# Will this change to a Trainium2 kernel pass its check?

The kernel runs 3 model parts in a row (switch, bloom560, glmedge) on the 8 cores of one Trainium2 chip. It is written with Tile and Bass and kept as a source tree under src/, which a build step joins into one file. The check builds it, runs it in the instruction-level simulator with the race detector on, and compares the outputs with a reference. The source before the change passes.

## The change

~~~diff
--- a/src/bloom/inputs.py
+++ b/src/bloom/inputs.py
@@ -1,13 +1,12 @@
 from src.bloom.config import D, KQ, MASKED, NEW, SPAN, TAIL
 from src.common.kinds import ALU, F32, P, bcast, rows
-from src.common.linear import accumulate
-from src.common.stream import Load, matrix, on_all_partitions
+from src.common.linear import accumulate, evacuate
+from src.common.stream import Load, matrix
 BL_LOADS = [
     Load("bl_wo", "experts", matrix("bloom560_w_o"), 4),
     Load("bl_up", "experts", matrix("bloom560_w_up"), 2),
-    Load("bl_bo", "bl.qkv", on_all_partitions("bloom560_b_o", D), 1),
-    Load("bl_bdown", "bl.qkv", on_all_partitions("bloom560_b_down", D), 1),
-    Load("bl_down", "bl.qkv", matrix("bloom560_w_down"), 4),
+    Load("bl_down", "bl.qkv", matrix("bloom560_w_down"), 4, (0, 12)),
+    Load("bl_down", "bl.proj", matrix("bloom560_w_down"), 4, (12, 16)),
 ]
 def clear_folded(env, b):
     for key, slot in (("tail", "bl_tail"), ("ga", "bl_ga"), ("ba", "bl_ba")):
@@ -27,6 +26,18 @@
         v = b[name]
         load(f"bloom560_{name[0]}_a", 1, v[:, 0, :], v[:, 1, :])
     env.w.group([tail] + [b[n] for n in ("wq", "wk", "wv", "ga", "ba")], dmas)
+def load_rows(env, b):
+    b["rows"] = env.sb("bl_rows")
+    env.w.group([b["rows"]], [(b["rows"][0:1, i, :], rows(env.ins[f"bloom560_b_{name}"], 0, [[D, 1], [1, D]]))
+                              for i, name in enumerate(("o", "down"))])
+def spread_rows(env, b):
+    for i, name in enumerate(("bo", "bdown")):
+        b[name] = env.sb("bl_" + name)
+        for n, on in ((0, "act"), (1, "dve")):
+            part = slice(n * 512, (n + 1) * 512)
+            ps = env.ps("low", [P, 512], F32)
+            accumulate(env, ps[:], [(env.consts.ones[0:1, :], b["rows"][0:1, i, part])])
+            evacuate(env, b[name][:, part], ps[:], on)
 def fold(env, b):
     nc = env.nc
     ps = env.ps("low", [P, 4], F32)
--- a/src/bloom/mlp.py
+++ b/src/bloom/mlp.py
@@ -26,15 +26,15 @@
         env.nc.scalar.copy(out=b["theirs"][theirs, part], in_=bank[theirs, 0:512])
         env.nc.vector.tensor_tensor(out=b["x2"][own, part], in0=bank[own, 0:512], in1=b["x2"][own, part], op=ALU.add)
     return use
-def swap(b, odd, ns):
+def swap(b, odd, n):
     own, theirs = (slice(0, HALF), slice(HALF, P))[::1 if odd else -1]
-    parts = [slice(n * 512, (n + 1) * 512) for n in ns]
-    b["link"].to_peer([(b["from"][own, part], b["theirs"][theirs, part]) for part in parts])
+    part = slice(n * 512, (n + 1) * 512)
+    return b["link"].to_peer(b["from"][own, part], b["theirs"][theirs, part])
 def finish(env, b, odd, n):
     own, part = slice(0, HALF) if odd else slice(HALF, P), slice(n * 512, (n + 1) * 512)
     return env.nc.vector.tensor_tensor(out=b["y1"][own, part], in0=b["x2"][own, part], in1=b["from"][own, part], op=ALU.add)
 def odd_tokens(env, b):
-    b["hid"], b["theirs"], b["turn"] = env.sb("bl_hid"), env.sb("bl_theirs"), 0
+    b["hid"], b["theirs"], b["y1"], b["turn"] = env.sb("bl_hid"), env.sb("bl_theirs"), env.sb("bl_y1"), 0
     env.w.open("bl.hot", env.arrived(b["pair"][:, 1]))
     tiles = iter(range(2 * KH))
     def folds(f, at):
@@ -51,23 +51,28 @@
         folds(f, {9: "dve", 11: "act", 13: "dve", 15: "act"})
     for n in range(2):
         use = sums(env, b, True, n)
-        for on in ("dve", "act", "dve") if n == 0 else ("act", "dve", "act"):
-            fold(env, next(tiles), on)
+        fold(env, next(tiles), "act" if n else "dve")
+        fold(env, next(tiles), "dve" if n else "act")
+        if n:
+            finish(env, b, True, 0)
+        fold(env, next(tiles), "act" if n else "dve")
         use()
+        if n == 0:
+            b["link"].run(swap(b, True, 0))
     assert not [*tiles]
-    swap(b, True, (0, 1))
-def even_tokens(env, b):
-    b["y1"] = env.sb("bl_y1")
+    b["link"].run(swap(b, True, 1), odd_half(env, b, 0))
+def odd_half(env, b, n):
+    part = slice(n * 512, (n + 1) * 512)
+    return b["link"].to_all(env.g["all"][:, part], b["y1"][0:HALF, part], [0, 1])
+def even_tokens(env, b, home):
     for f in range(AHEAD, KF):
         up(env, b, f, of_both(b, False), lambda h: h[:, 2:4, :][:, ::-1, :])
         if f == AHEAD:
-            for n in range(2):
-                finish(env, b, True, n)
+            finish(env, b, True, 1)
     env.nc.scalar.preload_act_table_set(EXP_LN)
-    mine = b["y1"][0:HALF, :]
-    b["odd_home"] = b["link"].from_ranks(env.g["all"][:], mine, [0, 1], b["every"][0:HALF, :, :])
+    b["link"].run(odd_half(env, b, 1), home("odd"))
     return sums(env, b, False, 0)
 def last_sums(env, b):
     sums(env, b, False, 1)()
-    swap(b, False, [1])
+    b["link"].run(swap(b, False, 1))
 
--- a/src/bloom/norm.py
+++ b/src/bloom/norm.py
@@ -35,7 +35,7 @@
 def residual(env, t, b):
     x = b["x"] = env.sb("bl_x")
     for to, n in ((0, 768), (768, 256)):
-        env.nc.gpsimd.tensor_tensor(out=x[:, to:to + n], in0=t["y0"][:, 0:n], in1=env.w["bl_bo"][:, 0, to:to + n], op=ALU.add)
+        env.nc.gpsimd.tensor_tensor(out=x[:, to:to + n], in0=t["y0"][:, 0:n], in1=b["bo"][:, to:to + n], op=ALU.add)
 def second_norm(env, row, x, out):
     gain, bias = env.vec["bloom560_g_m"], env.vec["bloom560_b_m"]
     row.close()
--- a/src/bloom/output.py
+++ b/src/bloom/output.py
@@ -1,18 +1,22 @@
 from src.bloom.mlp import HALF, finish
 from src.common.kinds import P
 from src.common.order import by_place
+def parts(env, b):
+    (odd, _), (even, _) = by_place(env.outs[1], "i r d")
+    return {"odd": (b["every"][0:HALF, :, :], b["y1"][0:HALF, :], odd)} | {
+        n: (b["every"][HALF:P, :, cols], b["y1"][HALF:P, cols], even[:, :, cols])
+        for n, cols in enumerate((slice(0, 512), slice(512, 1024)))}
+def home(env, b, part):
+    every, mine, _ = parts(env, b)[part]
+    return b["link"].home(every, mine)
 def early(env, b):
     finish(env, b, False, 0)
-    b["even_home"] = b["link"].home(b["every"][HALF:P, :, 0:512], b["y1"][HALF:P, 0:512])
+    b["link"].run(home(env, b, 0))
 def store_early(env, b):
-    (odd, _), (even, _) = by_place(env.outs[1], "i r d")
-    b["link"].store([(b["odd_home"], odd), (b["even_home"], even[:, :, 0:512])])
+    b["link"].store([(every, out) for every, _, out in (parts(env, b)[part] for part in ("odd", 0))])
 def last(env, b, g):
     finish(env, b, False, 1)
-    (_, _), (even, _) = by_place(env.outs[1], "i r d")
-    rest = b["every"][HALF:P, :, 512:1024]
-    b["link"].last_home([
-        (g["y"][:, :, :], g["sum"][:], env.outs[2][:, :].rearrange("t (r n) -> t r n", r=8)),
-        (rest, b["y1"][HALF:P, 512:1024], even[:, :, 512:1024])])
+    b["link"].last_home([(g["y"][:, :, :], g["sum"][:], env.outs[2][:, :].rearrange("t (r n) -> t r n", r=8)),
+                         parts(env, b)[1]])
     b["link"].close()
 
--- a/src/bloom/plan.py
+++ b/src/bloom/plan.py
@@ -18,8 +18,9 @@
     Slot("bl_slope", (2,), "sw.qkv", "bl.attn", "f32"),
     Slot("bl_gap_raw", (SPAN,), "sw.qkv", "sw.attn", "i32"),
     Slot("bl_bias", (2, SPAN), "sw.qkv", "bl.attn", "f32"),
-    Slot("bl_bo", (1, D), "bl.qkv", "bl.proj"),
-    Slot("bl_bdown", (1, D), "bl.qkv", "bl.proj"),
+    Slot("bl_rows", (2, D), "sw.proj", "bl.norm", parts=1),
+    Slot("bl_bo", (D,), "bl.norm", "bl.proj"),
+    Slot("bl_bdown", (D,), "bl.norm", "bl.proj"),
     Slot("bl_x", (D,), "bl.qkv", "bl.proj", "f32"),
     Slot("bl_stats", (4, 6), "sw.combine", "bl.proj", "f32"),
     Slot("bl_agg", (2,), "sw.combine", "bl.proj", "f32"),
@@ -36,7 +37,7 @@
     Slot("bl_hid", (KF, 256), "bl.hot", "bl.last"),
     Slot("bl_theirs", (D,), "bl.hot", "gl.out"),
     Slot("bl_from", (D,), "bl.proj", "gl.out"),
-    Slot("bl_y1", (D,), "bl.cold", "gl.out"),
+    Slot("bl_y1", (D,), "bl.hot", "gl.out"),
     Slot("bl_y1_every", (8, D), "bl.proj", "gl.out"),
 ]
 
--- a/src/bloom/project.py
+++ b/src/bloom/project.py
@@ -28,6 +28,6 @@
     keep_warm(env, 4, "wide")
     nc.scalar.preload_act_table(ACT.Gelu_apprx_tanh)
     mine, theirs = (b["pair"][:, who].rearrange("p k t -> p (k t)") for who in range(2))
-    b["link"].to_peer([(theirs, mine)])
-    nc.gpsimd.tensor_tensor(out=x2[:], in0=x2[:], in1=env.w["bl_bdown"][:, 0, :], op=ALU.add)
+    b["link"].run(b["link"].to_peer(theirs, mine))
+    nc.gpsimd.tensor_tensor(out=x2[:], in0=x2[:], in1=b["bdown"][:], op=ALU.add)
 
--- a/src/common/consts.py
+++ b/src/common/consts.py
@@ -14,8 +14,8 @@
         make_identity(nc, self.ident[:])
         self.warm = env.sb("c_warm")
         nc.vector.memset(self.warm[:], 0.0)
-        self.one = env.sb("c_one")
-        nc.vector.memset(self.one[:], 1.0)
+        self.ones = env.sb("c_ones")
+        nc.vector.memset(self.ones[:], 1.0)
     def select(self, name, cols, fill, keep, op, base, step, down):
         env, nc = self.env, self.env.nc
         tile = env.sb(name)
--- a/src/common/exchange.py
+++ b/src/common/exchange.py
@@ -19,39 +19,40 @@
     def __init__(self, env, buffers, count):
         self.env, self.guard = env, directed(env, buffers, count)
         self.cc = self.guard.__enter__()
-        self.sems = list(self.cc.sems)
+        self.sems, self.homes = list(self.cc.sems), {}
     def close(self):
         assert not self.sems
         self.guard.__exit__(None, None, None)
     def take(self, count=1):
         taken, self.sems = self.sems[:count], self.sems[count:]
         return taken
-    def to_peer(self, sends):
-        sems = self.take(len(sends))
+    def run(self, *steps):
         for arm in arms(self.env):
+            for send, _ in steps:
+                send(arm)
+        for _, behind in steps:
+            behind()
+    def to_peer(self, dst, src):
+        (sem,) = self.take()
+        def send(arm):
             peer, mask = peer_of(arm)
-            for sem, (dst, src) in zip(sems, sends):
-                self.cc.remote_dma(dst, src, remote_sem=sem, pid=peer.pnc, routing_id=peer.rid, dma_engine_mask=mask)
-        for sem, (dst, _) in zip(sems, sends):
-            self.cc.wait_inc(sem, 16, acquire=[dst])
-    def from_ranks(self, dst, src, senders, every):
-        recv, home = self.take(2)
+            self.cc.remote_dma(dst, src, remote_sem=sem, pid=peer.pnc, routing_id=peer.rid, dma_engine_mask=mask)
+        return send, lambda: self.cc.wait_inc(sem, 16, acquire=[dst])
+    def to_all(self, dst, src, senders):
+        (sem,) = self.take()
         rows = src.shape[0]
-        for arm in arms(self.env):
+        def send(arm):
             if rank_of(arm) in senders:
                 first = senders.index(rank_of(arm)) * rows
-                self.cc.remote_dma_fused(fan_out(arm, recv, dst[first:first + rows], src))
-            self.to_root(arm, home, every, src)
-        self.cc.wait_inc(recv, len(senders) * FAN_ENGINES, acquire=[dst])
-        return home, every
+                self.cc.remote_dma_fused(fan_out(arm, sem, dst[first:first + rows], src))
+        return send, lambda: self.cc.wait_inc(sem, len(senders) * FAN_ENGINES, acquire=[dst])
+    def home(self, every, mine):
+        (sem,) = self.take()
+        self.homes[every.tensor.name, str(every)] = sem
+        return lambda arm: self.to_root(arm, sem, every, mine), lambda: None
     def all_to_all(self, dst, src, pattern):
         (sem,) = self.take()
         self.cc.wait_inc(sem, self.cc.remote_dma_broadcast_einops(dst, src, remote_sem=sem, rearrange=pattern), acquire=[dst])
-    def home(self, every, mine):
-        (sem,) = self.take()
-        for arm in arms(self.env):
-            self.to_root(arm, sem, every, mine)
-        return sem, every
     def to_root(self, arm, sem, every, mine):
         root, mask = reach(arm, 0)
         self.cc.remote_dma(every[:, rank_of(arm), :], mine, remote_sem=sem, pid=root.pnc, routing_id=root.rid,
@@ -59,7 +60,8 @@
     def store(self, stores):
         for arm in arms(self.env):
             if not rank_of(arm):
-                for (sem, every), out in stores:
+                for every, out in stores:
+                    sem = self.homes[every.tensor.name, str(every)]
                     self.cc.wait_inc(sem, sum(engines_between(r, 0) for r in range(8)), acquire=[every])
                     self.env.nc.gpsimd.dma_start(out=out, in_=every)
     def last_home(self, sends):
--- a/src/common/plan.py
+++ b/src/common/plan.py
@@ -5,7 +5,7 @@
     Slot("c_mirror", (128,), "sw.norm", "sw.attn"),
     Slot("c_natural", (128,), "sw.qkv", "bl.norm"),
     Slot("c_placed", (128,), "sw.qkv", "bl.attn"),
-    Slot("c_one", (1,), "sw.norm", "gl.out"),
+    Slot("c_ones", (128,), "sw.norm", "bl.norm"),
     Slot("c_note", (1,), "sw.norm", "gl.out", bufs=2),
     Slot("c_warm", (512,), "sw.norm", "gl.out"),
     Slot("c_before", (128,), "sw.norm", "sw.combine"),
--- a/src/common/stream.py
+++ b/src/common/stream.py
@@ -1,6 +1,6 @@
 from dataclasses import dataclass
 from typing import Callable
-from src.common.kinds import P, rows
+from src.common.kinds import P
 from src.common.order import after
 RING = 6
 @dataclass
@@ -16,8 +16,6 @@
         w = w[:, :] if tile is None else w[tile, :, :]
         return w.rearrange("(k p) c -> p k c", p=P)
     return source
-def on_all_partitions(name, width):
-    return lambda env: rows(env.ins[name], 0, [[0, P], [width, 1], [1, width]])
 class Stream:
     def __init__(self, env, loads):
         self.env, self.loads, self.tiles, self.turn = env, loads, {}, 0
--- a/src/glm/inputs.py
+++ b/src/glm/inputs.py
@@ -1,7 +1,9 @@
 from src.common.stream import Load, matrix
 GL_LOADS = [
     Load("gl_gate", "bl.qkv", matrix("glmedge_w_gate"), 4),
-    Load("gl_up", "bl.proj", matrix("glmedge_w_up"), 4),
-    Load("gl_down", "bl.hot", matrix("glmedge_w_down"), 2),
+    Load("gl_up", "bl.proj", matrix("glmedge_w_up"), 4, (0, 8)),
+    Load("gl_up", "bl.hot", matrix("glmedge_w_up"), 4, (8, 16)),
+    Load("gl_down", "bl.hot", matrix("glmedge_w_down"), 2, (0, 4)),
+    Load("gl_down", "gl.hidden", matrix("glmedge_w_down"), 2, (4, 6)),
 ]
 
--- a/src/glm/prep.py
+++ b/src/glm/prep.py
@@ -7,7 +7,9 @@
     g["ht"] = [env.sb(f"gl_ht{half}") for half in range(2)]
     for half, on in ((0, "dve"), (1, "act")):
         flipped = transpose_blocks(env, "low" if half else "mid", g["all"][:, half * 512:(half + 1) * 512], 4)
-        evacuate(env, g["ht"][half][:], flipped[:], on)
+        copied = evacuate(env, g["ht"][half][:], flipped[:], on)
+        if half == 0:
+            env.w.open("gl.hidden", copied)
 def scales(env, g):
     sums = env.sb("gl_sums")
     for half, on in ((0, "dve"), (1, "act")):
--- a/src/schedule.py
+++ b/src/schedule.py
@@ -74,6 +74,7 @@
     sw_combine.output(env, t, first, bl_norm.watch_first(env, t))
 def while_tokens_travel(env):
     sw_route.turn_pickers(env, env.t)
+    bl_inputs.load_rows(env, env.b)
     keep_warm(env, 10)
     bl_inputs.fold(env, env.b)
 def bloom(env):
@@ -81,7 +82,8 @@
     env.enter("bl.norm")
     bl_norm.first_norm(env, t, b)
     bl_qkv.share(env, b)
-    keep_warm(env, 22)
+    bl_inputs.spread_rows(env, b)
+    keep_warm(env, 18)
     env.enter("bl.qkv")
     rest_of_v = bl_qkv.project(env, b)
     bl_norm.residual(env, t, b)
@@ -97,13 +99,13 @@
     env.enter("bl.hot")
     bl_mlp.odd_tokens(env, b)
     env.enter("bl.cold")
-    b["use"] = bl_mlp.even_tokens(env, b)
+    b["use"] = bl_mlp.even_tokens(env, b, lambda part: bl_output.home(env, b, part))
 def glm(env):
     b, g = env.b, env.g
     env.enter("gl.hidden")
     gl_prep.turn(env, g)
     b["use"]()
-    bl_mlp.swap(b, False, [0])
+    b["link"].run(bl_mlp.swap(b, False, 0))
     gl_prep.scales(env, g)
     env.t["store_y0"]()
     bl_output.early(env, b)
~~~

## Review

The diff renames consts.one to consts.ones, widens c_one to c_ones and ends its lifetime at bl.norm instead of gl.out; it also drops even_home, odd_home and on_all_partitions. Which lines of src/ still use the old names, the ones tile, or the changed exchange calls?

~~~text
$ grep -rnE 'consts\.ones?\b|c_one|odd_home|even_home|on_all_partitions|last_home|to_peer|from_ranks|\.home\(|store_early|all_to_all|bl_bo|bl_bdown|w\.open\(|directed\(|Exchange\(|watch_first' src
src/bloom/norm.py:19:def watch_first(env, t):
src/bloom/norm.py:38:        env.nc.gpsimd.tensor_tensor(out=x[:, to:to + n], in0=t["y0"][:, 0:n], in1=env.w["bl_bo"][:, 0, to:to + n], op=ALU.add)
src/bloom/output.py:6:    b["even_home"] = b["link"].home(b["every"][HALF:P, :, 0:512], b["y1"][HALF:P, 0:512])
src/bloom/output.py:7:def store_early(env, b):
src/bloom/output.py:9:    b["link"].store([(b["odd_home"], odd), (b["even_home"], even[:, :, 0:512])])
src/bloom/output.py:14:    b["link"].last_home([
src/bloom/inputs.py:4:from src.common.stream import Load, matrix, on_all_partitions
src/bloom/inputs.py:8:    Load("bl_bo", "bl.qkv", on_all_partitions("bloom560_b_o", D), 1),
src/bloom/inputs.py:9:    Load("bl_bdown", "bl.qkv", on_all_partitions("bloom560_b_down", D), 1),
src/bloom/mlp.py:32:    b["link"].to_peer([(b["from"][own, part], b["theirs"][theirs, part]) for part in parts])
src/bloom/mlp.py:38:    env.w.open("bl.hot", env.arrived(b["pair"][:, 1]))
src/bloom/mlp.py:68:    b["odd_home"] = b["link"].from_ranks(env.g["all"][:], mine, [0, 1], b["every"][0:HALF, :, :])
src/bloom/project.py:18:            env.w.open("bl.proj", first)
src/bloom/project.py:31:    b["link"].to_peer([(theirs, mine)])
src/bloom/project.py:32:    nc.gpsimd.tensor_tensor(out=x2[:], in0=x2[:], in1=env.w["bl_bdown"][:, 0, :], op=ALU.add)
src/bloom/plan.py:21:    Slot("bl_bo", (1, D), "bl.qkv", "bl.proj"),
src/bloom/plan.py:22:    Slot("bl_bdown", (1, D), "bl.qkv", "bl.proj"),
src/bloom/attend.py:2:from src.common.exchange import all_to_all
src/bloom/attend.py:32:    all_to_all(env, b["mix_in"][:], b["mix_t"][:], "R p S t -> S p R t")
src/bloom/qkv.py:46:                env.w.open("bl.qkv", mm)
src/switch/experts.py:1:from src.common.exchange import Broadcasts, all_to_all
src/switch/experts.py:15:    all_to_all(env, t["in"][:], t["out"][:], "R p S x -> S p R x")
src/switch/experts.py:69:        env.w.open("experts", env.arrived(t["in"]))
src/switch/attend.py:3:from src.common.exchange import all_to_all
src/switch/attend.py:33:    all_to_all(env, t["mix_in"][:], t["mix_t"][:], "R p S t -> S p R t")
src/schedule.py:47:    env.w.open("start")
src/schedule.py:74:    sw_combine.output(env, t, first, bl_norm.watch_first(env, t))
src/schedule.py:112:    bl_output.store_early(env, b)
src/common/stream.py:19:def on_all_partitions(name, width):
src/common/consts.py:17:        self.one = env.sb("c_one")
src/common/plan.py:8:    Slot("c_one", (1,), "sw.norm", "gl.out"),
src/common/attention.py:33:                self.env.w.open(f"{self.layer}.attn", mm)
src/common/exchange.py:14:def all_to_all(env, dst, src, pattern):
src/common/exchange.py:16:def directed(env, shared, sems=1):
src/common/exchange.py:20:        self.env, self.guard = env, directed(env, buffers, count)
src/common/exchange.py:29:    def to_peer(self, sends):
src/common/exchange.py:37:    def from_ranks(self, dst, src, senders, every):
src/common/exchange.py:47:    def all_to_all(self, dst, src, pattern):
src/common/exchange.py:65:    def last_home(self, sends):
src/common/exchange.py:85:    with directed(env, [every[:, :, :]]) as cc:
(41 lines in all)
~~~

The old names stand only in lines the diff rewrites, but consts.py:17 shows self.one with no reader under the prefix consts., and the methods of the exchange are defined in exchange.py. How does the exchange take semaphores, close and run last_home?

~~~text
$ cat -n src/common/exchange.py | sed -n '1,80p'
1	from concourse.bass import Dst, RemoteDMATransfer, Src
2	from src.common.kinds import GROUPS
3	from src.common.routes import CROSSING, ENGINE_PAIRS, FAN_ENGINES, arms, engines_between, peer_of, rank_of, reach
4	class Broadcasts:
5	    def __init__(self, env, buffers, stream=None):
6	        self.guard = env.tc.collective(replica_groups=GROUPS, shared_outs=buffers, sems=len(buffers), stream=stream)
7	        self.buffers, self.cc = buffers, self.guard.__enter__()
8	    def send(self, sources, kind, pattern):
9	        counts = [self.cc.remote_dma_broadcast_einops(dst, src, remote_sem=sem, **{kind: pattern})
10	                  for sem, dst, src in zip(self.cc.sems, self.buffers, sources)]
11	        for sem, inc, dst in zip(self.cc.sems, counts, self.buffers):
12	            self.cc.wait_inc(sem, inc, acquire=[dst])
13	        self.guard.__exit__(None, None, None)
14	def all_to_all(env, dst, src, pattern):
15	    Broadcasts(env, [dst]).send([src], "rearrange", pattern)
16	def directed(env, shared, sems=1):
17	    return env.tc.collective(replica_groups=GROUPS, shared_outs=shared, sems=sems, alternate_barrier_sems=True)
18	class Link:
19	    def __init__(self, env, buffers, count):
20	        self.env, self.guard = env, directed(env, buffers, count)
21	        self.cc = self.guard.__enter__()
22	        self.sems = list(self.cc.sems)
23	    def close(self):
24	        assert not self.sems
25	        self.guard.__exit__(None, None, None)
26	    def take(self, count=1):
27	        taken, self.sems = self.sems[:count], self.sems[count:]
28	        return taken
29	    def to_peer(self, sends):
30	        sems = self.take(len(sends))
31	        for arm in arms(self.env):
32	            peer, mask = peer_of(arm)
33	            for sem, (dst, src) in zip(sems, sends):
34	                self.cc.remote_dma(dst, src, remote_sem=sem, pid=peer.pnc, routing_id=peer.rid, dma_engine_mask=mask)
35	        for sem, (dst, _) in zip(sems, sends):
36	            self.cc.wait_inc(sem, 16, acquire=[dst])
37	    def from_ranks(self, dst, src, senders, every):
38	        recv, home = self.take(2)
39	        rows = src.shape[0]
40	        for arm in arms(self.env):
41	            if rank_of(arm) in senders:
42	                first = senders.index(rank_of(arm)) * rows
43	                self.cc.remote_dma_fused(fan_out(arm, recv, dst[first:first + rows], src))
44	            self.to_root(arm, home, every, src)
45	        self.cc.wait_inc(recv, len(senders) * FAN_ENGINES, acquire=[dst])
46	        return home, every
47	    def all_to_all(self, dst, src, pattern):
48	        (sem,) = self.take()
49	        self.cc.wait_inc(sem, self.cc.remote_dma_broadcast_einops(dst, src, remote_sem=sem, rearrange=pattern), acquire=[dst])
50	    def home(self, every, mine):
51	        (sem,) = self.take()
52	        for arm in arms(self.env):
53	            self.to_root(arm, sem, every, mine)
54	        return sem, every
55	    def to_root(self, arm, sem, every, mine):
56	        root, mask = reach(arm, 0)
57	        self.cc.remote_dma(every[:, rank_of(arm), :], mine, remote_sem=sem, pid=root.pnc, routing_id=root.rid,
58	                           dma_engine_mask=mask)
59	    def store(self, stores):
60	        for arm in arms(self.env):
61	            if not rank_of(arm):
62	                for (sem, every), out in stores:
63	                    self.cc.wait_inc(sem, sum(engines_between(r, 0) for r in range(8)), acquire=[every])
64	                    self.env.nc.gpsimd.dma_start(out=out, in_=every)
65	    def last_home(self, sends):
66	        sems = self.take(len(sends))
67	        for arm in arms(self.env):
68	            for sem, (every, mine, _) in zip(sems, sends):
69	                self.to_root(arm, sem, every, mine)
70	            if not rank_of(arm):
71	                for sem, (every, _, _) in zip(sems, sends):
72	                    self.cc.wait_inc(sem, sum(engines_between(r, 0) for r in range(8)), acquire=[every])
73	        for queue, (every, _, out) in zip((self.env.nc.sync, self.env.nc.scalar), sends):
74	            queue.dma_start(out=out, in_=every)
75	def fan_out(arm, recv, slot, src):
76	    near, far = ([pair for pair in ENGINE_PAIRS if bool(pair & CROSSING) == crosses] for crosses in (False, True))
77	    sends = []
78	    for to in range(8):
79	        core, _ = reach(arm, to)
80	        mask = (near if to // 4 == rank_of(arm) // 4 else far).pop()
~~~

The diff's hunks in schedule.py add the calls that load and spread the bias rows, hand home to even_tokens and wrap the even swap in run where it stands. In which order are fold, first_norm, residual, odd_tokens, even_tokens and swap emitted?

~~~text
$ cat -n src/schedule.py | sed -n '28,107p'
28	         "bl.cold", "gl.hidden", "gl.down", "bl.last", "gl.out"]
29	def run(tc, ins, outs):
30	    slots = COMMON_SLOTS + SW_SLOTS + BL_SLOTS + GL_SLOTS + attention_slots("sw") + attention_slots("bl")
31	    env = Env(tc, ins, outs, slots, ORDER, sw_inputs.SW_LOADS + bl_inputs.BL_LOADS + gl_inputs.GL_LOADS)
32	    with tc.manual_schedule():
33	        switch(env)
34	        bloom(env)
35	        glm(env)
36	    env.close()
37	def switch(env):
38	    t, b = env.t, env.b
39	    env.enter("sw.norm")
40	    sw_inputs.load_tokens(env, t)
41	    sw_inputs.load_attention(env, t)
42	    env.find_core()
43	    env.consts.first()
44	    sw_inputs.load_tables(env, t)
45	    sw_inputs.load_own(env, t)
46	    late = env.vec.load(LATE, "v_late_rows")
47	    env.w.open("start")
48	    sw_qkv.norm(env, t)
49	    sw_qkv.gained_weights(env, t)
50	    env.consts.rest()
51	    sw_attend.prepare(env, t)
52	    bl_inputs.clear_folded(env, b)
53	    bl_inputs.load_folded(env, b)
54	    env.enter("sw.qkv")
55	    sw_qkv.project(env, t)
56	    env.consts.orders()
57	    bl_inputs.alibi(env, b)
58	    env.enter("sw.attn")
59	    t["v"] = env.sb("sw_v")
60	    sw_attend.attend(env, t, sw_qkv.values(env, t))
61	    sw_attend.swap(env, t)
62	    env.enter("sw.proj")
63	    env.vec.turn(LATE, late, "v_late")
64	    keep_warm(env, 3, "wide")
65	    sw_route.busiest(env, t)
66	    sw_route.setup(env, t)
67	    keep_warm(env, 5)
68	    sw_project.project_out(env, t)
69	    first = sw_experts.one_round(env, t, meanwhile=lambda: while_tokens_travel(env))
70	    env.enter("sw.combine")
71	    sw_combine.more_rounds(env, t)
72	    bl_qkv.open_share(env, b)
73	    keep_warm(env, 13, "wide")
74	    sw_combine.output(env, t, first, bl_norm.watch_first(env, t))
75	def while_tokens_travel(env):
76	    sw_route.turn_pickers(env, env.t)
77	    keep_warm(env, 10)
78	    bl_inputs.fold(env, env.b)
79	def bloom(env):
80	    t, b = env.t, env.b
81	    env.enter("bl.norm")
82	    bl_norm.first_norm(env, t, b)
83	    bl_qkv.share(env, b)
84	    keep_warm(env, 22)
85	    env.enter("bl.qkv")
86	    rest_of_v = bl_qkv.project(env, b)
87	    bl_norm.residual(env, t, b)
88	    sw_combine.publish(env, t)
89	    env.enter("bl.attn")
90	    bl_attend.attend(env, b, rest_of_v)
91	    bl_attend.swap(env, b)
92	    keep_warm(env, 12)
93	    env.enter("bl.proj")
94	    gl_output.clear(env, env.g)
95	    bl_project.open_link(env, b, env.g)
96	    bl_project.project_out(env, b)
97	    env.enter("bl.hot")
98	    bl_mlp.odd_tokens(env, b)
99	    env.enter("bl.cold")
100	    b["use"] = bl_mlp.even_tokens(env, b)
101	def glm(env):
102	    b, g = env.b, env.g
103	    env.enter("gl.hidden")
104	    gl_prep.turn(env, g)
105	    b["use"]()
106	    bl_mlp.swap(b, False, [0])
107	    gl_prep.scales(env, g)
~~~

exchange.py:23-28 hands out a fixed list of semaphores by slicing, and schedule.py:95 opens that link. The diff splits the odd half into two to_all steps, so it may take one semaphore more. Which count and which shared buffers does open_link pass, and what surrounds the bdown read?

~~~text
$ cat -n src/bloom/project.py | sed -n '1,33p'
1	from src.bloom.config import D
2	from src.bloom.norm import RowStats, second_norm
3	from src.common.exchange import Link
4	from src.common.kinds import ACT, ALU
5	from src.common.linear import accumulate, halves, keep_warm
6	def open_link(env, b, g):
7	    b["pair"], b["from"], b["every"] = env.sb("bl_pair"), env.sb("bl_from"), env.sb("bl_y1_every")
8	    env.nc.gpsimd.memset(b["every"][64:128, :, 512:1024], 0.0)
9	    b["link"] = Link(env, [b["pair"][:, 1].rearrange("p k t -> p (k t)"), b["from"][:], g["all"][:], g["parts"][:, :, :],
10	                           b["every"][:, :, :], g["y"][:, :, :]], 11)
11	def project_out(env, b):
12	    nc = env.nc
13	    x2, row = env.sb("bl_x2"), RowStats(env)
14	    def product(ps, n):
15	        first, _ = accumulate(env, ps[:], (
16	            (b["mix_in"][:, c, :], env.w["bl_wo"][:, c, n * 512:(n + 1) * 512]) for c in range(8)))
17	        if n == 0:
18	            env.w.open("bl.proj", first)
19	    def residual(ps, n):
20	        part = slice(n * 512, (n + 1) * 512)
21	        nc.vector.tensor_tensor(out=x2[:, part], in0=ps[:], in1=b["x"][:, part], op=ALU.add)
22	        for at in (0, 256):
23	            row.take(x2[:, n * 512 + at:n * 512 + at + 256])
24	    halves(env, D, product, residual)
25	    b["x2"] = x2
26	    keep_warm(env, 10, "wide")
27	    second_norm(env, row, x2, b["pair"][:, 0])
28	    keep_warm(env, 4, "wide")
29	    nc.scalar.preload_act_table(ACT.Gelu_apprx_tanh)
30	    mine, theirs = (b["pair"][:, who].rearrange("p k t -> p (k t)") for who in range(2))
31	    b["link"].to_peer([(theirs, mine)])
32	    nc.gpsimd.tensor_tensor(out=x2[:], in0=x2[:], in1=env.w["bl_bdown"][:, 0, :], op=ALU.add)
~~~

project.py:9-10 passes 11 semaphores and project.py:8 clears columns 512:1024 of every's upper half, a range the final home fills. The earlier list hid one line. Who in src/glm takes from the link, reads all and y, and opens phases there?

~~~text
$ grep -rnE 'link|g\["all"\]|g\["y"\]|g\["parts"\]|w\.open|\.ones?\b|env\.w\[|wait|store' src/glm
src/glm/down.py:15:            nc.tensor.matmul(ps[:], lhsT=g["hid_t"][k // 3][:, k % 3, :], rhs=env.w["gl_down"][:, k, cols], start=k == 0,
src/glm/output.py:6:    g["all"], g["parts"], g["y"] = (env.sb(f"gl_{n}") for n in ("all", "parts", "y"))
src/glm/output.py:7:    env.nc.gpsimd.memset(g["y"][:], 0.0)
src/glm/output.py:9:    b["link"].all_to_all(g["parts"][:], g["part"][:], "R p (S n) -> S p R n")
src/glm/output.py:12:    accumulate(env, ps[:], ((env.consts.ident[:], g["parts"][:, r, :]) for r in range(8)))
src/glm/output.py:14:    env.nc.vector.tensor_tensor(out=g["sum"][:], in0=ps[:], in1=g["all"][:, bass.ds((env.pid & 3) * OUT, OUT)], op=ALU.add)
src/glm/fold.py:5:    nc, w, gain, k = env.nc, env.w["gl_gate" if i < KH else "gl_up"], env.vec["glmedge_g_m"], i % KH
src/glm/hidden.py:12:                             rhs=env.w["gl_" + name][:, k, n * HALF:(n + 1) * HALF], start=k == 0, stop=k == KH - 1)
src/glm/prep.py:9:        flipped = transpose_blocks(env, "low" if half else "mid", g["all"][:, half * 512:(half + 1) * 512], 4)
src/glm/prep.py:14:        sum_squares(env, sums[:, half:half + 1], g["all"][:, half * 512:(half + 1) * 512], env.sb("gl_sq")[:], on=on)
~~~

glm/output.py:9 takes one semaphore from the link through its own all_to_all, so that taker counts beside the ones in the diff. Starting from schedule.py:107, in which order do home, all_to_all, the last swap and last_home take from the 11, and so which one comes short?

~~~text
$ cat -n src/schedule.py | sed -n '105,122p'
105	    b["use"]()
106	    bl_mlp.swap(b, False, [0])
107	    gl_prep.scales(env, g)
108	    env.t["store_y0"]()
109	    bl_output.early(env, b)
110	    gl_hidden.hidden(env, g)
111	    env.enter("gl.down")
112	    bl_output.store_early(env, b)
113	    gl_down.down(env, g)
114	    gl_output.spread(env, b, g)
115	    env.enter("bl.last")
116	    bl_mlp.last_sums(env, b)
117	    env.enter("gl.out")
118	    gl_output.total(env, g)
119	    bl_output.last(env, b, g)
~~~

Takers run in the order 1 pair, 2 odd swaps, 2 to_all, odd home, swap at line 106, early, all_to_all, last swap, then last_home with 2 wanted: 12 for 11. Does the library hand out exactly the count asked, and does its collective refuse an unacquired or unsent shared buffer?

~~~text
$ grep -rnE 'shared_outs|alternate_barrier_sems|self\.sems\b|acquired|def wait_inc|never (waited|acquired)' lib/concourse
(library or docs, not printed)
~~~

The library grep pointed to the collective's description near tile.py:619-692; it did not yet show the number of semaphores handed out or what an unsent buffer meets. Does that description tie the sems list to the count asked and say what the entry and exit do with shared buffers?

~~~text
$ cat -n lib/concourse/tile.py | sed -n '608,687p'
(library or docs, not printed)
~~~

The description does not tie the list length to the count; it says that the readiness of data is declared through acquire= or acquire_for_writing= of wait_inc and that the token does not imply it. The diff gives loads a fifth field and opens gl.hidden from prep.py. Does Load accept a range of blocks, and how does Stream order the parts of one tile by phase?

~~~text
$ cat -n src/common/stream.py | sed -n '1,80p'
1	from dataclasses import dataclass
2	from typing import Callable
3	from src.common.kinds import P, rows
4	from src.common.order import after
5	RING = 6
6	@dataclass
7	class Load:
8	    slot: str
9	    window: str
10	    source: Callable
11	    step: int
12	    part: tuple = (0, None)
13	def matrix(name, tile=None):
14	    def source(env):
15	        w = env.ins[name]
16	        w = w[:, :] if tile is None else w[tile, :, :]
17	        return w.rearrange("(k p) c -> p k c", p=P)
18	    return source
19	def on_all_partitions(name, width):
20	    return lambda env: rows(env.ins[name], 0, [[0, P], [width, 1], [1, width]])
21	class Stream:
22	    def __init__(self, env, loads):
23	        self.env, self.loads, self.tiles, self.turn = env, loads, {}, 0
24	        self.sems = [env.tc.alloc_semaphore(f"stream{i}") for i in range(RING)]
25	    def group(self, tiles, dmas, behind=None):
26	        sem = self.sems[self.turn % RING]
27	        self.turn += 1
28	        with self.env.tc.tile_critical(name="loads", done={(sem, 16 * len(dmas)): tiles}) as section:
29	            for dst, src in dmas:
30	                self.env.nc.sync.dma_start(out=dst, in_=src).then_inc(sem, 16)
31	        if behind is not None:
32	            after(self.env, section, behind)
33	    def open(self, window, behind=None):
34	        for load in self.loads:
35	            if load.window == window:
36	                src = load.source(self.env)
37	                if load.slot not in self.tiles:
38	                    self.tiles[load.slot] = self.env.sb(load.slot)
39	                dst, (first, last) = self.tiles[load.slot], load.part
40	                steps = [slice(k, k + load.step) for k in range(first, last or src.shape[1], load.step)]
41	                self.group([dst], [(dst[:, k, :], src[:, k, :]) for k in steps], behind)
42	    def __getitem__(self, slot):
43	        return self.tiles[slot]
~~~

stream.py:12 and 39-40 accept the range, so parts of one tile load through one ring of 6 semaphores by window. The diff also lengthens bl_y1 and adds bl_rows from sw.proj. Which lines of src/common place the slots in SBUF and test their phases?

~~~text
$ grep -rnE 'def (sb|ps|enter|place|close|find_core|arrived|__getattr__|pack|layout)\b|alloc|Slot\("(bl_|gl_|c_)|class (Slot|Env|Plan)' src/common
src/common/arena.py:10:class Slot:
src/common/arena.py:21:def place(slots, order):
src/common/arena.py:46:    def enter(self, stage):
src/common/stream.py:24:        self.sems = [env.tc.alloc_semaphore(f"stream{i}") for i in range(RING)]
src/common/plan.py:4:    Slot("c_ident", (128,), "sw.norm", "gl.out"),
src/common/plan.py:5:    Slot("c_mirror", (128,), "sw.norm", "sw.attn"),
src/common/plan.py:6:    Slot("c_natural", (128,), "sw.qkv", "bl.norm"),
src/common/plan.py:7:    Slot("c_placed", (128,), "sw.qkv", "bl.attn"),
src/common/plan.py:8:    Slot("c_one", (1,), "sw.norm", "gl.out"),
src/common/plan.py:9:    Slot("c_note", (1,), "sw.norm", "gl.out", bufs=2),
src/common/plan.py:10:    Slot("c_warm", (512,), "sw.norm", "gl.out"),
src/common/plan.py:11:    Slot("c_before", (128,), "sw.norm", "sw.combine"),
src/common/plan.py:12:    Slot("c_block", (128,), "sw.norm", "sw.combine"),
src/common/plan.py:13:    Slot("c_raw", (128,), "sw.norm", "sw.attn", "i32"),
src/common/plan.py:14:    Slot("c_count", (128,), "sw.norm", "sw.combine", "f32"),
src/common/plan.py:15:    Slot("c_eps0", (1,), "sw.norm", "gl.hidden", "f32"),
src/common/plan.py:16:    Slot("c_eps1", (1,), "sw.norm", "bl.proj", "f32"),
src/common/env.py:7:class Env:
src/common/env.py:16:    def find_core(self):
src/common/env.py:19:    def enter(self, stage):
src/common/env.py:23:            self.pipe_sems[key] = self.tc.alloc_semaphore("_".join(str(x) for x in key))
src/common/env.py:28:    def arrived(self, tile):
src/common/env.py:31:    def sb(self, name):
src/common/env.py:33:    def ps(self, name, shape, dtype):
src/common/env.py:35:    def close(self):
src/common/attention.py:22:    def sb(self, name):
src/common/exchange.py:23:    def close(self):
~~~

The grep points to arena.py:10-46 for Slot and place. It did not yet show how bytes are chosen. Does place give overlapping lifetimes separate bytes and test the total, and does asking for a slot outside its phases fail?

~~~text
$ cat -n src/common/arena.py | sed -n '1,75p'
1	from dataclasses import dataclass
2	from math import prod
3	from concourse import mybir
4	from src.common.kinds import BF16, F32, P
5	SBUF_BYTES = 212_863 // 32 * 32
6	SIZE = {"bf16": 2, "f32": 4, "i32": 4}
7	BANKS = {"wide": (0, 2, 2), "mid": (4, 1, 2), "low": (6, 1, 2)}
8	BANK_BYTES = 2048
9	@dataclass
10	class Slot:
11	    name: str
12	    shape: tuple
13	    first: str
14	    last: str
15	    dtype: str = "bf16"
16	    bufs: int = 1
17	    parts: int = P
18	    @property
19	    def bytes(self):
20	        return -(-prod(self.shape) * SIZE[self.dtype] // 32) * 32
21	def place(slots, order):
22	    at = {stage: i for i, stage in enumerate(order)}
23	    spans = {s.name: (at[s.first], at[s.last]) for s in slots}
24	    assert len(spans) == len(slots), "two slots have one name"
25	    placed, offsets = [], {}
26	    for s in sorted(slots, key=lambda s: (spans[s.name][0] - spans[s.name][1], -s.bytes * s.bufs)):
27	        a, b = spans[s.name]
28	        taken = sorted((o, o + n) for o, n, c, d in placed if c <= b and a <= d)
29	        off = 0
30	        for lo, hi in taken:
31	            if off + s.bytes * s.bufs <= lo:
32	                break
33	            off = max(off, hi)
34	        assert off + s.bytes * s.bufs <= SBUF_BYTES, f"{s.name}: {off} + {s.bytes * s.bufs} bytes do not fit"
35	        placed.append((off, s.bytes * s.bufs, a, b))
36	        offsets[s.name] = off
37	    return offsets
38	class Arena:
39	    def __init__(self, env, slots, order):
40	        self.slots = {s.name: s for s in slots}
41	        self.offsets = place(slots, order)
42	        self.types = {"bf16": BF16, "f32": F32, "i32": mybir.dt.int32}
43	        self.pool = env.stack.enter_context(env.tc.tile_pool(name="arena", bufs=1))
44	        self.banks = env.stack.enter_context(env.tc.psum_pool(name="banks", bufs=1))
45	        self.order, self.now, self.count = list(order), 0, 0
46	    def enter(self, stage):
47	        self.now += 1
48	        assert self.order[self.now - 1] == stage, f"stage {stage} is out of order"
49	    def sbuf(self, name):
50	        s = self.slots[name]
51	        now = self.order[self.now - 1]
52	        live = self.order[self.order.index(s.first):self.order.index(s.last) + 1]
53	        assert now in live, f"{name} lives in {live}, not in {now}"
54	        self.count += 1
55	        return self.pool.tile(
56	            [s.parts, *s.shape], self.types[s.dtype], name=f"{name}_{self.count}", tag=name, bufs=s.bufs,
57	            offset=self.offsets[name])
58	    def psum(self, name, shape, dtype):
59	        first, banks, bufs = BANKS[name]
60	        self.count += 1
61	        assert prod(shape[1:]) * (4 if dtype == F32 else 2) <= banks * BANK_BYTES
62	        return self.banks.tile(
63	            shape, dtype, name=f"{name}_{self.count}", tag=name, bufs=bufs, offset=first * BANK_BYTES,
64	            padded_shape=[P, banks * BANK_BYTES // (4 if dtype == F32 else 2)] if len(shape) == 2 else None)
~~~

arena.py:28-34 keeps overlapping lifetimes on separate bytes and tests the total; whether the new sum fits was not shown. The diff keys homes with str(every) on access patterns built twice. Does lib/concourse/bass.py define a text form of an access pattern for the lookup in store?

~~~text
$ grep -rnE '^(@dataclass.*|class (AP|AccessPattern|Tile|TileAP|TensorHandle|SBTensorHandle)\b.*)|def __(repr|str)__|^AP =|import .*\bAP\b' lib/concourse/bass.py
(nothing)
~~~

The last grep showed no text form of an access pattern in bass.py, so the str(every) lookup stays open; total bytes and the reuse of stream semaphores also stay unread. The link's count is settled: 12 takes against 11. Does the check end with the zeros of project.py:8 in the last part of the even rows?

## Verdict

1. The change splits the odd half's fan-out into two to_all steps and moves the bias rows from broadcast loads to matmuls.
2. Before, the takes were pair 1, odd swaps 2, from_ranks 2, even swap 1, early home 1, glm/output.py:9 1, last swap 1, last_home 2: 11, the count at project.py:10.
3. Now they are pair 1, odd swaps 2, to_all 2, odd home 1, even swap 1, early home 1, all_to_all 1, last swap 1, last_home 2: 12. The diff leaves 11.
4. schedule.py:108-119 puts last_home last. take (exchange.py:26-28) slices, so it returns one semaphore without an error. The zip at lines 68 and 71 then sends and awaits g["y"] alone, and the assert in close sees an empty list.
5. Lines 73-74 zip queues with sends, so the scalar queue still stores every's upper half, columns 512:1024. project.py:8 set that range to 0.0, so it is written memory. The even rows' last 512 columns are stored as zeros.
6. Phases: bl_rows, bl_bo and bl_y1 are requested within their spans, and arena.py:28-34 separates live slots. stream.py:39-40 handles partial loads.
7. Open: total bytes, reuse of the six stream semaphores, evacuate's return, and the text key of homes. These weigh less than the settled shortfall.

Forecast: wrong values.

## The check

~~~text
tile_stack_switch_bloom560_glmedge.py: 43 modules, 1704 lines
Relative error of output 0 in the simulator: 3.939e-03
Relative error of output 1 in the simulator: 4.995e-01
Relative error of output 2 in the simulator: 7.617e-03
E   AssertionError: relative error 4.994728e-01 > 2e-2 in output 1
E   assert 0.4994728455025107 < 0.02
1 failed
~~~

## Finding the cause

The run ended in wrong values: output 1 alone fails, at 0.4995, as zeros in the even rows' last 512 columns would give. The likely cure is to raise the 11 of project.py:10 to 12. Does tile.py show a bound on the semaphores that one collective may ask for?

~~~text
$ grep -rnE 'sems (<=|<|>|>=) |len\(self\.sems\)|(ring|slots?) of [0-9A-Za-z_]+ semaphores|COLLECTIVE_SEM|NUM_.*SEM|sems: int|at most .*sem' lib/concourse/tile.py
(library or docs, not printed)
~~~

At tile.py:2042 the query collective_fits compares the count asked with NUM_COLLECTIVE_SEM_LANES, which line 54 imports from tile_scheduler_rust, and the docstring near 2038 speaks of a ring that grows on demand. What value does that constant have in the stubs, and is 12 within it?

~~~text
$ grep -rnE NUM_COLLECTIVE_SEM_LANES lib/concourse
(library or docs, not printed)
~~~

The stub at tile_scheduler_rust.pyi:33 declares the bound as an integer without a value, so those lines do not show that 12 is within it. Does a count of 12 at project.py:10 build, and does output 1 then agree with the reference?

The message names output 1 with relative error 0.4995, while outputs 0 and 2 agree. The link opened at src/bloom/project.py:9-10 holds 11 semaphores. The change splits the odd half's fan-out from one receive into two to_all steps, so the takers want 12: pair 1, odd swaps 2, to_all 2, odd home 1, even swap 1, early home 1, glm all_to_all 1, last swap 1, last_home 2. Link.take slices, so last_home, the final taker, gets one semaphore, and zip drops its second send and wait. The scalar queue still stores that part, which holds the zeros of project.py:8. A quarter of output 1, the even rows' columns 512:1024, is then zero, and the square root of a quarter is 0.5. The split call odd_half in mlp.py set it off.

~~~diff
--- a/src/bloom/project.py
+++ b/src/bloom/project.py
@@ -7,7 +7,7 @@
     b["pair"], b["from"], b["every"] = env.sb("bl_pair"), env.sb("bl_from"), env.sb("bl_y1_every")
     env.nc.gpsimd.memset(b["every"][64:128, :, 512:1024], 0.0)
     b["link"] = Link(env, [b["pair"][:, 1].rearrange("p k t -> p (k t)"), b["from"][:], g["all"][:], g["parts"][:, :, :],
-                           b["every"][:, :, :], g["y"][:, :, :]], 11)
+                           b["every"][:, :, :], g["y"][:, :, :]], 12)
 def project_out(env, b):
     nc = env.nc
     x2, row = env.sb("bl_x2"), RowStats(env)
~~~

With 12 semaphores last_home sends and awaits both parts, so output 1 likely falls below the limit of 2e-2 and the check passes. The remaining risk is the library's bound on semaphores for one collective, whose value was not printed; if 12 exceeds it, the build likely refuses.

~~~text
tile_stack_switch_bloom560_glmedge.py: 43 modules, 1704 lines
Relative error of output 0 in the simulator: 3.939e-03
Relative error of output 1 in the simulator: 6.661e-03
Relative error of output 2 in the simulator: 7.617e-03
1 passed
~~~

## Why

The change replaces from_ranks, which took two semaphores, with two to_all steps and a home for the odd rows, which take three, so the link's takers want 12 while src/bloom/project.py:10 still passes 11. Link.take in src/common/exchange.py slices its list, so last_home, the final taker, gets one semaphore for two sends. Its zip drops the second, columns 512:1024 of the even rows in bl_y1_every, yet the scalar queue still stores that part, which project.py:8 set to 0.0. Output 1 alone failed, at 0.4995; changing only 11 to 12 brought it to 6.661e-03 and the check passed. No run printed the stored zeros. Here a link count equal to its takers' sum, 11 for 11 and 12 for 12, passed, while 11 for 12 gave wrong values.

Read before the verdict: src/common/exchange.py:1-80, src/schedule.py:28-107, src/bloom/project.py:1-33, src/schedule.py:105-122, lib/concourse/tile.py:608-687, src/common/stream.py:1-80, src/common/arena.py:1-75.
